# Will this change to a Trainium2 kernel pass its check?

The kernel runs 3 model parts in a row (gemma1b, dsv2, olmo1) on the 8 cores of one Trainium2 chip. It is written with Tile and Bass and kept as a source tree under src/, which a build step joins into one file. The check builds it, runs it in the instruction-level simulator with the race detector on, and compares the outputs with a reference. The source before the change passes.

## The change

~~~diff
--- a/src/common/kit.py
+++ b/src/common/kit.py
@@ -7,6 +7,7 @@
 from src.common.stream import Stream
 BF = mybir.dt.bfloat16
 F32 = mybir.dt.float32
+I32 = mybir.dt.int32
 ALU = mybir.AluOpType
 ACT = mybir.ActivationFunctionType
 X = mybir.AxisListType.X
--- a/src/common/stream.py
+++ b/src/common/stream.py
@@ -1,6 +1,8 @@
 from src.common.lanes import Mark
 def tiles(dram, k0, k1, p=128):
     return dram[p * k0 : p * k1, :].rearrange("(k p) c -> p k c", p=p)
+def columns(total, each):
+    return [slice(c, min(c + each, total)) for c in range(0, total, each)]
 class Stream:
     def __init__(self, k, depth=16):
         self.k, self.depth, self.count = k, depth, 0
--- a/src/dsv2/inputs.py
+++ b/src/dsv2/inputs.py
@@ -1,8 +1,8 @@
 import concourse.bass as bass
 from src.common.consts import Batch
 from src.common.kit import BF
-from src.common.stream import tiles
-from src.dsv2.config import FF, HIDDEN, PAD
+from src.common.stream import columns, tiles
+from src.dsv2.config import D, FF, HIDDEN, PAD
 def load_small(k):
     batch = Batch(k, k.pool, "dsv2_small")
     for name in ("cos", "sin"):
@@ -15,17 +15,18 @@
 def load_tiles(k, name, k0, k1, after=()):
     out = {"w_q": "d_wq_raw", "w_lift": "d_lift", "w_o": "d_wo"}[name]
     k.m.setdefault(("loaded", out), []).append(k.stream.load(k.sb[out][:, k0:k1, :], tiles(k.ins[f"dsv2_{name}"], k0, k1), after))
-def load_up(k, name, k0, k1, after):
-    out = k.sb[f"d_{name}"][:, FF * k0 : FF * k1].rearrange("p (k c) -> p k c", c=FF)
-    k.m.setdefault(f"d_{name}", []).append(k.stream.load(out, tiles(k.ins[f"dsv2_w_{name}"], k0, k1), after))
+def load_up(k, name, c, after):
+    out, c = k.sb[f"d_{name}"][:, 0 : FF * 16].rearrange("p (k c) -> p k c", c=FF), columns(FF, FF // 2)[c]
+    for k0 in (0, 8):
+        src = tiles(k.ins[f"dsv2_w_{name}"], k0, k0 + 8)[:, :, c]
+        k.m.setdefault(f"d_{name}", []).append(k.stream.load(out[:, k0 : k0 + 8, c], src, after))
 def pad(k, after):
     k.pool.wait(after)
     for name in ("d_gate", "d_up"):
         k.m["d_pad"] = k.pool.done(k.nc.gpsimd.memset(k.sb[name][:, 16 * FF : 16 * FF + PAD], 0.0))
-def load_down(k, k0, k1, after):
-    down, n, full = k.ins["dsv2_w_down"], HIDDEN[-1][1], min(k1, 5)
-    if k0 < full:
-        k.m.setdefault("d_down", []).append(k.stream.load(k.sb["d_down"][:, k0:full, :], tiles(down, k0, full), after))
-    if k1 == 6:
-        k.m.setdefault("d_down", []).append(k.stream.load(k.sb["d_down"][0:n, 5, :], down[640:684, :], after))
+def load_down(k, after):
+    down, n = k.ins["dsv2_w_down"], HIDDEN[-1][1]
+    for c in columns(D, 256):
+        k.m.setdefault("d_down", []).append(k.stream.load(k.sb["d_down"][:, 0:5, c], tiles(down, 0, 5)[:, :, c], after))
+    k.m["d_down"].append(k.stream.load(k.sb["d_down"][0:n, 5, :], down[640:684, :], after))
 
--- a/src/dsv2/lift.py
+++ b/src/dsv2/lift.py
@@ -2,7 +2,7 @@
 from src.common.norms import column_sums
 from src.common.ops import activate, mm, rsqrt, tt
 def _latents(k, g, j):
-    return k.sb[f"kvT{g}"][:, 0, 128 * j : 128 * j + 128]
+    return k.sb[f"kvT{g}"][:, 128 * j : 128 * j + 128]
 def latent_squares(k, g):
     k.m["lat_sq", g] = []
     for j in range(4):
--- a/src/dsv2/mlp.py
+++ b/src/dsv2/mlp.py
@@ -5,7 +5,7 @@
     (_, n), (h, c0), h0 = GROUPS[g], half(g), HIDDEN[j][0]
     k.pe.wait(k.m["d_pad"], k.m[w], k.m["xg", h], k.banks.free[bank])
     for kt in range(16):
-        t = mm(k, k.banks.acc(bank, 128, n), k.sb[w][:, FF * kt + h0 : FF * kt + h0 + 128], k.sb[f"xg{h}"][:, kt // 2, kt % 2, c0 : c0 + n],
+        t = mm(k, k.banks.acc(bank, 128, n), k.sb[w][:, FF * kt + h0 : FF * kt + h0 + 128], k.sb[f"xg{h}"][:, kt // 2, 128 * (kt % 2) + c0 : 128 * (kt % 2) + c0 + n],
                kt == 0, kt == 15, mark=kt == 15)
     return t
 def up_tile(k, g, j, banks):
@@ -36,16 +36,17 @@
     lane.wait(t)
     out = src[:, 4 * quad : 4 * quad + 4, i, :]
     e = k.banks.free[bank] = act_copy(k, out, y) if on_act else copy(k.dve, out, y)
-    if quad == 0:
-        k.m["d_y first", g] = e
-    else:
-        k.m["d_y", g, i] = k.exchange.scatter(sb[f"d_y_dst{g}"][:, :, i, :], src[:, :, i, :], "R p S t -> S p R t", after=[k.m["d_y first", g], e])
-def finish(k, g, i, bank):
+    k.m["d_y part", g, i, quad] = e
+    if i and quad:
+        parts = [k.m["d_y part", g, a, b] for a in (0, 1) for b in (0, 1)]
+        k.m["d_y", g] = k.exchange.scatter(sb[f"d_y_dst{g}"][:], src[:], "R p S i t -> S p R i t", after=parts)
+def finish(k, g, bank):
     sb, (c0, n) = k.sb, GROUPS[g]
-    y = k.banks.acc(bank, 128, n)
-    k.pe.wait(k.m["d_y", g, i], k.banks.free[bank])
+    y = k.banks.acc(bank, 128, 2 * n)
+    k.pe.wait(k.m["d_y", g], k.banks.free[bank])
     for r in range(8):
-        t = mm(k, y, k.c["ident"], sb[f"d_y_dst{g}"][:, r, i, :], r == 0, r == 7, mark=r == 7)
+        t = mm(k, y, k.c["ident"], sb[f"d_y_dst{g}"][:, r, :, :], r == 0, r == 7, mark=r == 7)
     k.dve.wait(t)
-    k.m["y1b", g, i] = k.banks.free[bank] = tt(k.dve, sb["y1b"][:, i, c0 : c0 + n], y, sb["x2"][:, i, c0 : c0 + n], ALU.add)
+    cols, y = slice(c0, c0 + n), y.rearrange("p (i t) -> p i t", i=2)
+    k.m["y1b", g] = k.banks.free[bank] = tt(k.dve, sb["y1b"][:, :, cols], y, sb["x2"][:, :, cols], ALU.add)
 
--- a/src/dsv2/out.py
+++ b/src/dsv2/out.py
@@ -1,5 +1,5 @@
 import concourse.bass as bass
-from src.common.kit import ALU, F32, X
+from src.common.kit import ALU, F32, I32, X
 from src.common.norms import over_tokens, squares
 from src.common.ops import copy, mm, rsqrt, tt
 from src.dsv2.config import YT
@@ -17,28 +17,28 @@
     shape = lambda a: a.rearrange("p (r o t) -> p r o t", r=8, o=1)
     dve.wait(k.m["d_out", g], k.m["gains"])
     for m in (0, 1):
-        x = sb[f"yT{g}"][:, :, bass.ds((k.dve_pid * 2 + m) % YT, 1), :]
+        x = sb[f"yr{g}"][:, :, bass.ds((k.dve_pid * 2 + m) % YT, 1), :]
         a = tt(dve, shape(sb["x2"][:, m, _cols(g)]), shape(k.banks.acc(bank, 128, 128, 128 * m)), x, ALU.add)
     k.banks.free[bank] = k.m["x2", g] = a
     dve.wait(a)
-    e = tt(dve, sb["xg_src"][:, g, :, :], sb["x2"][:, :, _cols(g)], over_tokens(k.g["d_m"], 128), ALU.mult)
-    before = [k.m["y0b", 2], k.m["y0_rows", 2].read if g else None]
-    k.m["xg", g] = k.exchange.gather(sb[f"xg{g}"][:], sb["xg_src"][:, g, :, :], "R p m t -> S p R m t", after=[e, *before])
+    e = tt(dve, sb["xg_src"][:, g, 0:256].rearrange("p (m t) -> p m t", m=2), sb["x2"][:, :, _cols(g)], over_tokens(k.g["d_m"], 128), ALU.mult)
+    k.m["xg_src", g] = e
     k.m["x2_sq", g] = squares(k, sb["x2"][:, :, _cols(g)], a, sb["x2_sq"][:, :, _cols(g)])
-def send_sums(k, g, bank):
-    sb, src = k.sb, k.sb.tiny(f"part_src{g}", [128, 1], F32)
-    sb.tiny(f"part{g}", [128, 8, 1], F32)
+def send(k, g, bank):
+    sb = k.sb
     k.pe.wait(k.m["x2_sq", g], k.m["ones"], k.banks.free[bank])
     for m in (0, 1):
         t = mm(k, k.banks.acc(bank, 128, 1), sb["x2_sq"][:, m, _cols(g)], sb["ones"][:, 0:1], m == 0, m == 1, mark=m == 1)
     k.dve.wait(t)
-    a = k.banks.free[bank] = copy(k.dve, src[:], k.banks.acc(bank, 128, 1))
-    k.m["part", g] = k.exchange.gather(sb[f"part{g}"][:], src[:], "R p c -> S p R c", after=[a])
+    a = k.banks.free[bank] = copy(k.dve, sb["xg_src"].bitcast(F32)[:, g, 128:129], k.banks.acc(bank, 128, 1))
+    before = [k.m["y0b", 2], k.m["y0_rows", 2].read if g else None]
+    k.m["xg", g] = k.exchange.gather(sb[f"xg{g}"].bitcast(I32)[:], sb["xg_src"].bitcast(I32)[:, g, :], "R p c -> S p R c", after=[a, k.m["xg_src", g], *before])
 def token_scales(k, g, bank):
     sb = k.sb
     total, scale = sb.tiny(f"x2_total{g}", [128, 1], F32), sb.tiny(f"x2_scale{g}", [128, 1], F32)
-    k.dve.wait(k.m["part", g])
-    a = k.dve.done(k.nc.vector.tensor_reduce(out=total[:], in_=sb[f"part{g}"][:].rearrange("p r c -> p c r"), axis=X, op=ALU.add))
+    k.dve.wait(k.m["xg", g])
+    parts = sb[f"xg{g}"].bitcast(F32)[:, :, 128:129].rearrange("p r c -> p c r")
+    a = k.dve.done(k.nc.vector.tensor_reduce(out=total[:], in_=parts, axis=X, op=ALU.add))
     k.act.wait(a, k.m["eps"])
     a = rsqrt(k, scale[:], scale[:], total[:], 1.0 / 2048, sb["eps"][:])
     k.pe.wait(a, k.m["ident_f"], k.banks.free[bank])
--- a/src/dsv2/plan.py
+++ b/src/dsv2/plan.py
@@ -6,18 +6,20 @@
         ("d_down", [128, 6, 2048], BF))
     row("C", 27264, ("d_wq_raw", [128, 16, 384], BF), ("d_wkv_raw", [128, 16, 192], BF))
     row("A", 0, ("d_gate", [128, 16 * FF + PAD], BF), ("d_up", [128, 16 * FF + PAD], BF))
-    at = row("D", 43712, *((f"yT{h}", [128, 8, 9, 16], BF) for h in (0, 1)), *((f"r{h}", [128, 8, 16], F32) for h in (0, 1)),
-             *((f"kvT{h}", [128, 2, 512], BF) for h in (0, 1)), *((f"kv_src{h}", [128, 2, 64], BF) for h in (0, 1)))
-    row("D", at, ("qn", [128, 2, 256], BF), ("q_raw", [128, 256], BF), ("q_rot", [128, 256], BF), ("d_t1", [128, 128], F32),
+    at = row("D", 43712, *((f"yr{h}", [128, 8, 11, 16], BF) for h in (0, 1)),
+             *((f"kvT{h}", [128, 512], BF) for h in (0, 1)), *((f"kv_src{h}", [128, 64], BF) for h in (0, 1)),
+             *((f"k_raw{h}", [128, 128], BF) for h in (0, 1)))
+    at = row("D", at, ("qn", [128, 2, 256], BF), ("q_raw", [128, 256], BF), ("q_rot", [128, 256], BF), ("d_t1", [128, 128], F32),
         ("d_t2", [128, 128], F32), ("d_cosT", [128, 256], BF), ("d_sinT", [128, 256], BF), ("d_mix_src", [128, 2, 128], BF),
-        ("k_rot", [128, 256], BF), ("kn", [128, 2, 256], BF), ("x2", [128, 2, 256], F32))
-    row("D", 60096, ("fold", [128, 384], F32))
+        ("k_rot", [128, 256], BF), ("kn", [128, 2, 256], BF), ("fold", [128, 384], F32))
+    assert at <= 60096
+    row("D", 60096, ("x2", [128, 2, 256], F32))
     row("D", 0, ("lat_sq0", [128, 4, 128], BF), ("lat_r0", [128, 128], F32), ("d_prob0", [128, 2, 128], F32), ("d_probn0", [128, 2, 128], BF),
         ("d_probT0", [128, 2, 128], BF), ("d_v", [128, 2, 256], BF), ("d_mix0", [128, 8, 2, 128], BF))
     row("D", 8704, ("lat_sq1", [128, 4, 128], BF), ("lat_r1", [128, 128], F32), ("d_probn1", [128, 2, 256], BF), ("d_probT1", [128, 2, 256], BF))
     row("D", 13312, ("d_mix1", [128, 8, 2, 128], BF))
-    row("D", 17408, ("xg1", [128, 8, 2, 128], BF), ("d_prob1", [128, 2, 256], F32))
-    row("D", 27136, ("xg0", [128, 8, 2, 128], BF), ("xg_src", [128, 2, 2, 128], BF))
+    row("D", 17408, ("xg1", [128, 8, 258], BF), ("d_prob1", [128, 2, 256], F32))
+    row("D", 27136, ("xg0", [128, 8, 258], BF), ("xg_src", [128, 2, 258], BF))
     row("D", 12288, ("x2_sq", [128, 2, 256], BF))
     row("D", 0, ("r2", [128, 256], F32), ("d_a", [128, 6, 128], BF))
     row("D", 3584, ("y1_tok", [128, 2, 256], BF), *((f"d_hid{g}", [128, 6, n], BF) for g, (_, n) in enumerate(GROUPS)), ("y1b", [128, 2, 256], BF))
--- a/src/dsv2/project.py
+++ b/src/dsv2/project.py
@@ -1,33 +1,36 @@
 import concourse.bass as bass
-from src.common.kit import ALU
+from src.common.kit import ALU, F32
 from src.common.ops import mm, tt
 from src.dsv2.config import YT
+def y_of(k, g):
+    return k.sb[f"yr{g}"][:, :, 0:9, :]
+def r_of(k, g):
+    return k.sb[f"yr{g}"].bitcast(F32)[:].rearrange("p r a b -> p r (a b)")[:, :, 72:88]
 def latents(k, g, bank):
-    sb, out, y = k.sb, k.banks.acc(bank, 128, 128), k.sb[f"yT{g}"]
-    k.pe.wait(k.m["yT", g], k.m["d_wkv"], k.banks.free[bank])
-    for part in (0, 1):
-        for kt in range(YT):
-            w = sb["d_wkv"][:, kt, 64 * part : 64 * part + 128]
-            t = mm(k, out[:, 64 * part : 64 * part + 64], w, y[:, bass.ds(k.pe_parity * 4, 4), kt, :], kt == 0, kt == YT - 1, mark=kt == YT - 1)
-    parity = k.dve_pid % 2
-    k.dve.wait(t, k.m["r", g])
-    for part in (0, 1):
-        r, shape = sb[f"r{g}"][:, bass.ds(parity * 4, 4), :], lambda a: a.rearrange("p (a b) -> p a b", a=4)
-        e = tt(k.dve, shape(sb[f"kv_src{g}"][:, part, :]), shape(out[:, 64 * part : 64 * part + 64]), r, ALU.mult)
-    k.banks.free[bank] = e
-    out = sb[f"kvT{g}"][:].rearrange("p f (r t) -> p f r t", r=8)
-    k.m["kvT", g] = k.exchange.gather(out, sb[f"kv_src{g}"][:], "R p f t -> S p f R t", after=[e])
+    sb, out, y = k.sb, k.banks.acc(bank, 128, 192), y_of(k, g)
+    k.pe.wait(k.m["yr", g], k.m["d_wkv"], k.banks.free[bank])
+    for kt in range(YT):
+        mm(k, out[:, 0:64], sb["d_wkv"][:, kt, 0:128], y[:, bass.ds(k.pe_parity * 4, 4), kt, :], kt == 0, kt == YT - 1)
+    for kt in range(YT):
+        t = mm(k, out[:, 64:192], sb["d_wkv"][:, kt, 64:192], y[:, :, kt, :], kt == 0, kt == YT - 1, mark=kt == YT - 1)
+    k.dve.wait(t, k.m["yr", g])
+    quarter = lambda a: a.rearrange("p (a b) -> p a b", a=4)
+    e = tt(k.dve, quarter(sb[f"kv_src{g}"][:]), quarter(out[:, 0:64]), r_of(k, g)[:, bass.ds(k.dve_pid % 2 * 4, 4), :], ALU.mult)
+    k.m["kvT", g] = k.exchange.gather(sb[f"kvT{g}"][:].rearrange("p (r t) -> p r t", r=8), sb[f"kv_src{g}"][:], "R p t -> S p R t", after=[e])
+    every = lambda a: a.rearrange("p (a b) -> p a b", a=8)
+    k.m["k_raw", g] = k.banks.free[bank] = tt(k.dve, every(sb[f"k_raw{g}"][64:128, :]), every(out[64:128, 64:192]), r_of(k, g)[64:128], ALU.mult)
 def _cols(g):
     return slice(128 * g, 128 * g + 128)
 def query_tile(k, g, part, bank):
     sb = k.sb
-    k.pe.wait(k.m["yT", g], k.m["d_wq"], k.banks.free[bank])
+    k.pe.wait(k.m["yr", g], k.m["d_wq"], k.banks.free[bank])
     for kt in range(YT):
-        t = mm(k, k.banks.acc(bank, 128, 128), sb["d_wq"][:, kt, 128 * part : 128 * part + 128], sb[f"yT{g}"][:, :, kt, :],
+        t = mm(k, k.banks.acc(bank, 128, 128), sb["d_wq"][:, kt, 128 * part : 128 * part + 128], y_of(k, g)[:, :, kt, :],
                kt == 0, kt == YT - 1, mark=kt == YT - 1)
-    k.dve.wait(t, k.m["r", g])
+    k.dve.wait(t, k.m["yr", g])
     out = sb["q_raw"][:, _cols(g)] if part == 2 else sb["qn"][:, part, _cols(g)]
-    e = tt(k.dve, out, k.banks.acc(bank, 128, 128), sb[f"r{g}"][:].rearrange("p a b -> p (a b)"), ALU.mult)
+    by_core = lambda a: a.rearrange("p (a b) -> p a b", a=8)
+    e = tt(k.dve, by_core(out), by_core(k.banks.acc(bank, 128, 128)), r_of(k, g), ALU.mult)
     k.m["query", g, part] = k.banks.free[bank] = e
 def _rotate(k, out, raw, ready, bank, g, swap, twice=None):
     sb, dve, acc = k.sb, k.dve, k.banks.acc(bank, 128, 256)
@@ -46,6 +49,6 @@
     k.m["q_rot", g] = _rotate(k, k.sb["q_rot"][:, _cols(g)], k.sb["q_raw"][:, _cols(g)], k.m["query", g, 2], bank, g, k.c["swap64"])
 def rotate_keys(k, g, bank):
     rows = slice(64, 128)
-    raw = k.sb[f"kvT{g}"][rows, 1, 0:128]
-    k.m["k_rot", g] = _rotate(k, k.sb["k_rot"][:, _cols(g)], raw, k.m["kvT", g], bank, g, k.c["swap_twice"][rows, :], k.c["twice"][rows, :])
+    raw = k.sb[f"k_raw{g}"][rows, :]
+    k.m["k_rot", g] = _rotate(k, k.sb["k_rot"][:, _cols(g)], raw, k.m["k_raw", g], bank, g, k.c["swap_twice"][rows, :], k.c["twice"][rows, :])
 
--- a/src/dsv2/rows.py
+++ b/src/dsv2/rows.py
@@ -1,7 +1,7 @@
 from src.common.ops import copy, turn
 def rows(k, tile, bank):
     sb, cols = k.sb, slice(128 * tile, 128 * tile + 128)
-    k.pe.wait([k.m["y1b", g, m] for g in ((0, 1), (2,))[tile] for m in (0, 1)], k.banks.free[bank])
+    k.pe.wait([k.m["y1b", g] for g in ((0, 1), (2,))[tile]], k.banks.free[bank])
     for m in (0, 1):
         t = turn(k, k.banks.turn(bank, 128, 128, 128 * m), sb["y1b"][:, m, cols], k.c["ident"], mark=True)
     k.dve.wait(t)
--- a/src/gemma1b/finish.py
+++ b/src/gemma1b/finish.py
@@ -1,4 +1,4 @@
-from src.common.kit import ALU, F32
+from src.common.kit import ALU, F32, I32
 from src.common.norms import squares, token_scale
 from src.common.ops import act_copy, tt, turn
 from src.gemma1b.config import EACH, KT
@@ -7,27 +7,30 @@
 def start(k, g, bank):
     y, ready = total(k, g, bank)
     k.banks.free[bank] = norm_start(k, g, y, ready, k.g["g_m2"])
+def y0_of(k, g):
+    return k.sb[f"yr_src{g}"][:, 0:9, :]
 def end(k, g, bank):
-    sb, y = k.sb, k.sb[f"y0b{g}"][:]
+    sb, y = k.sb, y0_of(k, g)
     a = norm_end(k, g, bank)
     k.dve.wait(a)
     k.m["y0b", g] = k.m["norm free", g % 2] = tt(k.dve, y, sb[f"yg{g % 2}"][:], sb["x1"][:, :, own(g)], ALU.add)
     if g < 2:
-        k.m["yT", g] = k.exchange.gather(sb[f"yT{g}"][:], y, "R p k t -> S p R k t", after=[k.m["y0b", g]])
         k.m["y0 sq", g] = squares(k, y, k.m["y0b", g], sb[f"nsq{g % 2}"][:])
-def send_scale(k, g, bank):
-    sb, name = k.sb, f"r_src{g}"
+def send(k, g, bank):
+    sb, src = k.sb, k.sb[f"yr_src{g}"]
     ones = [sb["twos"][:] if kt < 7 else sb["ones"][:] for kt in range(KT)]
     ready = [k.m["y0 sq", g], k.m["twos"]]
-    a = k.m["norm free", g % 2] = token_scale(k, sb[f"nsq{g % 2}"][:], ready, sb.tiny(name, [128, EACH], F32)[:], 2048, bank, ones)
-    k.m["r", g] = k.exchange.gather(sb[f"r{g}"][:], sb[name][:], "R p t -> S p R t", after=[a])
+    scale = src.bitcast(F32)[:].rearrange("p a b -> p (a b)")[:, 72:88]
+    a = k.m["norm free", g % 2] = token_scale(k, sb[f"nsq{g % 2}"][:], ready, scale, 2048, bank, ones)
+    k.m["yr", g] = k.exchange.gather(sb[f"yr{g}"].bitcast(I32)[:].rearrange("p r a b -> p r (a b)"), src.bitcast(I32)[:].rearrange("p a b -> p (a b)"),
+                                      "R p f -> S p R f", after=[a, k.m["y0b", g]])
 def rows(k, g, banks):
     sb, done, before = k.sb, [], k.m.get("y0 read")
     k.pe.wait(k.m["y0b", g])
     for b, k0, k1 in ((banks[0], 0, 5), (banks[1], 5, 9)):
         k.pe.wait(k.banks.free[b])
         for kt in range(k0, k1):
-            t = turn(k, k.banks.turn(b, EACH, 128, 128 * (kt - k0)), sb[f"y0b{g}"][:, kt, :], k.c["ident"], mark=kt == k1 - 1)
+            t = turn(k, k.banks.turn(b, EACH, 128, 128 * (kt - k0)), y0_of(k, g)[:, kt, :], k.c["ident"], mark=kt == k1 - 1)
         k.act.wait(t, before)
         e = k.banks.free[b] = act_copy(k, sb["y0_tok"][:, 128 * k0 : 128 * k1], k.banks.turn(b, EACH, 128 * (k1 - k0)))
         done.append(e)
--- a/src/gemma1b/inputs.py
+++ b/src/gemma1b/inputs.py
@@ -1,7 +1,7 @@
 import numpy as np
 import concourse.bass as bass
 from src.common.consts import NEVER, Batch, inline
-from src.common.stream import tiles
+from src.common.stream import columns, tiles
 from src.gemma1b.config import FF, GROUPS, HIDDEN, KT, PAD, WINDOW
 def masks():
     out = []
@@ -24,10 +24,10 @@
     out = k.sb[name][:, FF * k0 : FF * k1].rearrange("p (k c) -> p k c", c=FF)
     k.m.setdefault(name, []).append(k.stream.load(out, tiles(k.ins[f"gemma1b_{name}"], k0, k1), after))
 def load_down(k, k0, k1, after=()):
-    down, n = k.ins["gemma1b_w_down"], HIDDEN[-1][1]
-    full = min(k1, 6)
-    if k0 < full:
-        k.m.setdefault("w_down", []).append(k.stream.load(k.sb["w_down"][:, k0:full, :], tiles(down, k0, full), after))
+    down, n, full = k.ins["gemma1b_w_down"], HIDDEN[-1][1], min(k1, 6)
+    for c in columns(1152, 288):
+        if k0 < full:
+            k.m.setdefault("w_down", []).append(k.stream.load(k.sb["w_down"][:, k0:full, c], tiles(down, k0, full)[:, :, c], after))
     if k1 == 7:
         k.m.setdefault("w_down", []).append(k.stream.load(k.sb["w_down"][0:n, 6, :], down[768:864, :], after))
 def pad(k):
--- a/src/gemma1b/plan.py
+++ b/src/gemma1b/plan.py
@@ -18,7 +18,7 @@
     for slot in (0, 1):
         at = row("D", at, (f"nsq{slot}", [128, KT, EACH], BF), (f"yg{slot}", [128, KT, EACH], F32), (f"x1g{slot}", [128, KT, EACH], F32))
     for g in range(GROUPS):
-        at = row("D", at, (f"h_src{g}", [128, KT, EACH], BF), (f"y0b{g}", [128, KT, EACH], BF))
+        at = row("D", at, (f"h_src{g}", [128, KT, EACH], BF), (f"yr_src{g}", [128, KT + 2, EACH], BF))
     at = row("D", at, ("y0_tok", [16, 1152], BF))
     assert at <= 43712
     for g in range(GROUPS):
--- a/src/olmo1/project.py
+++ b/src/olmo1/project.py
@@ -10,7 +10,7 @@
     k.m["o_rot"] = stt(dve, sb.tiny("o_rot", [128, 128], BF)[:], k.c["swap128"], k.g["sin"], temp[:], ALU.mult, ALU.add)
     k.m["ones_f"] = k.pool.done(k.nc.gpsimd.memset(sb.tiny("ones_f", [128, 1], F32)[:], 1.0))
 def send(k):
-    k.m["y1T"] = k.exchange.gather(k.sb["y1T"][:], k.sb["y1b"][:, :, 0:48], "R p m t -> S p R m t", after=[k.m["y1b", 0, 0], k.m["y1b", 0, 1]])
+    k.m["y1T"] = k.exchange.gather(k.sb["y1T"][:], k.sb["y1b"][:, :, 0:48], "R p m t -> S p R m t", after=[k.m["y1b", 0]])
 def center(k, bank):
     sb, y = k.sb, k.sb["y1T"][:].rearrange("p r m t -> p (r m) t")
     mean, t = column_sums(k, bank, [y[:, j, :] for j in range(16)], sb["over2048"][:], [k.m["y1T"], k.m["over2048"]])
--- a/src/schedule.py
+++ b/src/schedule.py
@@ -68,29 +68,29 @@
     attend.scores(k, 1, 3)
     qkv.values(k, 2)
     turn_x.own_x(k, 6)
+    inputs.load_down(k, 0, 2, k.pe.last)
     attend.turn_probs(k, 0, 4)
     attend.turn_probs(k, 1, 5)
     attend.mix(k, 7)
 def gemma1b_out(k):
     consts.turn_gains(k, 6)
     fold.turn_tables(k, 7)
-    inputs.load_down(k, 0, 3, k.m["mix"])
+    d_inputs.load_kv(k, [k.m["mix"], k.m["kr", "q", 1], k.m["xo"]])
+    for k0 in (0, 8):
+        d_inputs.load_tiles(k, "w_q", k0, k0 + 8)
     out.w_o(k, 0)
     for g in range(3):
         out.residual(k, g, (1, 6, 7)[g], 0)
     act_tables.use(k, "gelu")
 def stream_for_dsv2(k):
     done = [k.m["x1", 2], k.m["y_attn"]]
-    inputs.load_down(k, 3, 7, k.m["hT", 0])
-    d_inputs.load_kv(k, [k.m["kr", "q", 1], k.m["xo"]])
-    for k0 in (0, 8):
-        d_inputs.load_tiles(k, "w_q", k0, k0 + 8)
+    inputs.load_down(k, 2, 7, k.m["hT", 0])
     d_inputs.load_tiles(k, "w_lift", 0, 4)
     d_inputs.load_tiles(k, "w_o", 0, 16)
     d_inputs.pad(k, done)
-    for name in ("gate", "up"):
-        for k0 in (0, 4, 8, 12):
-            d_inputs.load_up(k, name, k0, k0 + 4, done)
+    for half in (0, 1):
+        for name in ("gate", "up"):
+            d_inputs.load_up(k, name, half, done)
 UP = ((0, 2), (1, 3))
 def gemma1b_down(k, g, banks=(0, 1, 2)):
     for c in range(3):
@@ -99,28 +99,25 @@
     up = lambda g, j: mlp.up_tile(k, g, j, UP[j % 2])
     for j in range(7):
         up(0, j)
+        for i in {1: (0, 1), 2: (2, 3), 3: (4, 5), 4: (6, 7), 5: (8,)}.get(j, ()):
+            fold.fold_tile(k, "wkv", i)
+    fold.fold_tile(k, "wq", 0)
     gemma1b_down(k, 0, (4, 5, 6))
-    for i in range(5):
-        fold.fold_tile(k, "wkv", i)
-    up(1, 0), up(1, 1)
-    for i in range(5, 9):
-        fold.fold_tile(k, "wkv", i)
-    up(1, 2)
-    act_tables.use(k, "exp")
+    for j in range(3):
+        up(1, j)
+        fold.fold_tile(k, "wq", 2 * j + 1), fold.fold_tile(k, "wq", 2 * j + 2)
+    act_tables.use(k, "exp")
+    up(1, 3)
     finish.start(k, 0, 7)
-    up(1, 3)
+    up(1, 4)
     finish.end(k, 0, 4)
-    up(1, 4)
-    finish.send_scale(k, 0, 5)
+    up(1, 5)
+    finish.send(k, 0, 5)
     act_tables.use(k, "gelu")
-    fold.fold_tile(k, "wq", 0), fold.fold_tile(k, "wq", 1)
-    up(1, 5)
-    fold.fold_tile(k, "wq", 2), fold.fold_tile(k, "wq", 3)
     up(1, 6)
+    fold.fold_tile(k, "wq", 7), fold.fold_tile(k, "wq", 8)
     act_tables.use(k, "exp")
     gemma1b_down(k, 1)
-    for i in range(4, 9):
-        fold.fold_tile(k, "wq", i)
     fold.fold_lift(k)
 def queries(k, g, banks):
     for part, bank in zip((2, 0, 1), banks):
@@ -130,6 +127,7 @@
     late = lambda j: mlp.late_tile(k, 2, j, UP[j % 2])
     project.latents(k, 0, 4)
     queries(k, 0, (5, 6, 7))
+    project.rotate_keys(k, 0, 4)
     late(0)
     finish.start(k, 1, 4)
     lift.latent_squares(k, 0)
@@ -138,8 +136,7 @@
     lift.keys(k, 0, 0, 6)
     lift.keys(k, 0, 1, 7)
     lift.latent_scales(k, 0, 4)
-    finish.send_scale(k, 1, 5)
-    project.rotate_keys(k, 0, 4)
+    finish.send(k, 1, 5)
     lift.values(k, 0, 5)
     lift.scale_keys(k, 0, 0, 6)
     lift.scale_keys(k, 0, 1, 7)
@@ -154,6 +151,7 @@
     late(5)
     project.latents(k, 1, 4)
     queries(k, 1, (5, 6, 7))
+    project.rotate_keys(k, 1, 4)
     late(6)
     act_tables.use(k, "gelu")
     mlp.late_act(k, 2)
@@ -163,7 +161,6 @@
     lift.keys(k, 1, 0, 6)
     lift.keys(k, 1, 1, 7)
     lift.latent_scales(k, 1, 4)
-    project.rotate_keys(k, 1, 3)
     lift.values(k, 1, 5)
     lift.scale_keys(k, 1, 0, 6)
     lift.scale_keys(k, 1, 1, 7)
@@ -176,15 +173,14 @@
     finish.end(k, 2, 3)
     d_out.residual(k, 0, 4)
     d_attend.turn_probs(k, 1, 0, 5)
+    d_out.send(k, 0, 0)
     d_attend.turn_probs(k, 1, 1, 4)
-    d_out.send_sums(k, 0, 0)
     d_attend.mix(k, 1, 0, 6)
     d_attend.mix(k, 1, 1, 7)
     finish.rows(k, 2, (2, 3))
     o_project.prepare(k)
 def stream_for_olmo1(k):
-    for k0 in (0, 2, 4):
-        d_inputs.load_down(k, k0, k0 + 2, k.m["folded"])
+    d_inputs.load_down(k, k.m["folded"])
     k.m["kT free"] = k.m["up done", 2]
     for c in (0, 1):
         o_inputs.load_keys(k, c, [k.m["query", 1, 1], k.m["down", 2]])
@@ -206,7 +202,7 @@
     d_out.w_o(k, 1, 4)
     d_out.residual(k, 1, 4)
     up(0, 3), up(0, 4)
-    d_out.send_sums(k, 1, 5)
+    d_out.send(k, 1, 5)
     up(0, 5)
     act_tables.use(k, "silu")
     d_mlp.act(k, 0)
@@ -216,8 +212,7 @@
     up(1, 1)
     turn_keys(k, (4, 5), 2, 3)
     up(1, 2)
-    for i in (0, 1):
-        d_mlp.finish(k, 0, i, 6 + i)
+    d_mlp.finish(k, 0, 6)
     o_project.send(k)
     up(1, 3)
     turn_keys(k, (4, 5), 4, 5)
@@ -246,8 +241,7 @@
     o_attend.turn_scores(k, 4, 5, 6)
     up(2, 3)
     o_attend.softmax(k, 5, 6)
-    for i in (0, 1):
-        d_mlp.finish(k, 1, i, 7)
+    d_mlp.finish(k, 1, 7)
     rows.rows(k, 0, 7)
     up(2, 4)
     o_attend.turn_probs(k, 5, 6)
@@ -261,8 +255,7 @@
     down(2, 1, 2, 3)
     for name, arrival in (("y0_rows0", k.m["y0_rows", 0]), ("y0_rows1", k.m["y0_rows", 1]), ("y0_rows2", k.m["y0_rows", 2]), ("y1_all0", k.m["y1_rows", 0])):
         k.finished.output(k.sp, name, arrival)
-    for i in (0, 1):
-        d_mlp.finish(k, 2, i, 6 + i)
+    d_mlp.finish(k, 2, 6)
     rows.rows(k, 1, 5)
 def run(k):
     gemma1b_attention(k)
~~~

## Review

The change moves tiles in row D, merges exchanges and reorders loads. Which files make up src/, so that the memory plans can be located?

~~~text
$ wc -l src/*
    1 src/NAME
  206 src/build.py
    3 src/common/act_tables.py
   35 src/common/arena.py
   10 src/common/banks.py
   71 src/common/consts.py
   28 src/common/exchange.py
   17 src/common/finished.py
   33 src/common/kit.py
   29 src/common/lanes.py
   23 src/common/norms.py
   28 src/common/ops.py
   21 src/common/softmax.py
   16 src/common/stream.py
    7 src/common/warm.py
   28 src/dsv2/attend.py
    8 src/dsv2/config.py
   42 src/dsv2/fold.py
   30 src/dsv2/inputs.py
   37 src/dsv2/lift.py
   50 src/dsv2/mlp.py
   47 src/dsv2/out.py
   26 src/dsv2/plan.py
   50 src/dsv2/project.py
    9 src/dsv2/rows.py
   35 src/gemma1b/attend.py
    9 src/gemma1b/config.py
   35 src/gemma1b/finish.py
   49 src/gemma1b/inputs.py
   61 src/gemma1b/mlp.py
   43 src/gemma1b/out.py
   28 src/gemma1b/plan.py
   57 src/gemma1b/qkv.py
   18 src/gemma1b/tables.py
   45 src/gemma1b/turn_x.py
   32 src/main.py
   57 src/olmo1/attend.py
    3 src/olmo1/config.py
   14 src/olmo1/inputs.py
   14 src/olmo1/keys.py
   19 src/olmo1/out.py
   15 src/olmo1/plan.py
   46 src/olmo1/project.py
  278 src/schedule.py
 1713 total
~~~

The listing gave src/gemma1b/plan.py as 28 lines. Which gemma tiles lie in row D, and how much room do the wider yr_src tiles have below the limit 43712?

~~~text
$ cat -n src/gemma1b/plan.py | sed -n '1,28p'
1	from src.common.kit import BF, F32
2	from src.gemma1b.config import EACH, FF, GROUPS, KT, OWN, PAD
3	BLOCK = 8704
4	def place(k):
5	    row = k.sb.row
6	    row("A", 0, ("x_tok", [128, 3, 1152], BF), ("xT", [128, 9, 384], BF), ("w_k", [128, 9, 256], BF), ("w_v", [128, 9, 256], BF),
7	        ("w_q", [128, 9, 256], BF), ("w_o", [128, 8, 1152], BF))
8	    row("B", 0, ("w_gate", [128, KT * FF + PAD], BF), ("w_up", [128, KT * FF + PAD], BF), ("w_down", [128, 7, 1152], BF))
9	    row("C", 22656, ("junk", [128, 3, 1152], BF), ("x48", [48, 1152], BF))
10	    at = row("D", 0, ("mask", [128, 2, 384], BF), ("cos", [128, 3, 128], BF), ("sin", [128, 3, 128], BF), ("head_gains", [1, 512], BF),
11	             ("ck", [128, 3, 256], F32), ("sk", [128, 3, 256], F32), ("cq", [128, 2, 256], F32), ("sq", [128, 2, 256], F32),
12	             ("kT", [128, 2, 384], BF), ("qT", [128, 2, 192], BF), ("v", [128, 3, 256], BF), ("t1", [128, 2, 256], F32),
13	             ("t2", [128, 2, 256], F32), ("kr", [128, 2, 256], BF), ("prob", [128, 2, 384], F32), ("probn", [128, 2, 384], BF),
14	             ("probT", [128, 3, 192], BF))
15	    at = row("D", at, ("mix_src", [128, 8, 2, 24], BF), ("mix", [128, 8, 2, 24], BF), ("cos_q", [128, 2, 128], BF), ("sin_q", [128, 2, 128], BF))
16	    assert at <= 32768
17	    at = row("D", 32768, ("xo", [128, KT, OWN], BF), ("x1", [128, KT, OWN], F32))
18	    for slot in (0, 1):
19	        at = row("D", at, (f"nsq{slot}", [128, KT, EACH], BF), (f"yg{slot}", [128, KT, EACH], F32), (f"x1g{slot}", [128, KT, EACH], F32))
20	    for g in range(GROUPS):
21	        at = row("D", at, (f"h_src{g}", [128, KT, EACH], BF), (f"y0b{g}", [128, KT, EACH], BF))
22	    at = row("D", at, ("y0_tok", [16, 1152], BF))
23	    assert at <= 43712
24	    for g in range(GROUPS):
25	        row("D", BLOCK * g, (f"hT{g}", [128, 8, KT, EACH], BF), (f"hid{g}", [128, 7, 128], BF), (f"y_src{g}", [128, 8, KT, EACH], BF),
26	            (f"y_dst{g}", [128, 8, KT, EACH], BF))
27	    row("D", BLOCK * 2 + 2304 + 1792, ("gate2", [128, 7, 128], BF))
28	    row("D", BLOCK * GROUPS, ("act1", [128, 2, 128], BF))
~~~

The listing gave src/olmo1/plan.py as 15 lines. Which olmo tiles lie over the dsv2 tiles that the change moves?

~~~text
$ cat -n src/olmo1/plan.py | sed -n '1,15p'
1	from src.common.kit import BF, F32
2	def place(k):
3	    row = k.sb.row
4	    row("B", 0, ("o_kT", [128, 96, 128], BF), ("o_w", [128, 16, 768], BF))
5	    row("B", 24576 + 8192, ("y2_all", [48, 8, 256], BF))
6	    row("C", 0, ("o_keys", [128, 2, 16, 128], BF))
7	    at = row("C", 0, ("o_v0", [128, 64, 128], BF), ("y1T", [128, 8, 2, 48], BF), ("o_c", [128, 16, 48], BF), ("o_sq", [128, 16, 48], BF),
8	             ("o_mix", [128, 8, 2, 48], BF))
9	    assert at <= 22656
10	    row("D", 43712, ("o_v1", [128, 32, 128], BF), ("o_wo", [128, 16, 256], BF))
11	    at = row("D", 40960, ("o_e", [96, 128], F32), ("o_p", [96, 128], BF), ("o_pT", [128, 96], BF), ("o_qk", [128, 4, 48], BF),
12	             ("o_vT", [128, 96], F32), ("o_q", [128, 96], BF), ("o_qxk", [128, 96], F32))
13	    assert at <= 43712
14	    row("D", 25600, ("o_cg", [128, 16, 48], BF))
15	    row("D", 31232, ("o_s", [128, 96], F32))
~~~

The plans give these hazards. xg0 grows to 4128 bytes at D 27136, so it now ends at 31264 and runs over o_s at 31232; xg1 ends at 21536, over y_src2 and gate2 at 21504; y0_tok now reaches 42464, over o_vT at 42304; o_v1 and o_wo cover moved tiles. What does src/schedule.py run before the olmo scores?

~~~text
$ cat -n src/schedule.py | sed -n '161,240p'
161	    lift.latent_squares(k, 1)
162	    gemma1b_down(k, 2)
163	    lift.keys(k, 1, 0, 6)
164	    lift.keys(k, 1, 1, 7)
165	    lift.latent_scales(k, 1, 4)
166	    project.rotate_keys(k, 1, 3)
167	    lift.values(k, 1, 5)
168	    lift.scale_keys(k, 1, 0, 6)
169	    lift.scale_keys(k, 1, 1, 7)
170	    d_out.w_o(k, 0, 4)
171	    d_attend.scores(k, 1, 0, 6)
172	    d_attend.scores(k, 1, 1, 7)
173	    finish.rows(k, 0, (0, 1))
174	    finish.start(k, 2, 2)
175	    finish.rows(k, 1, (0, 1))
176	    finish.end(k, 2, 3)
177	    d_out.residual(k, 0, 4)
178	    d_attend.turn_probs(k, 1, 0, 5)
179	    d_attend.turn_probs(k, 1, 1, 4)
180	    d_out.send_sums(k, 0, 0)
181	    d_attend.mix(k, 1, 0, 6)
182	    d_attend.mix(k, 1, 1, 7)
183	    finish.rows(k, 2, (2, 3))
184	    o_project.prepare(k)
185	def stream_for_olmo1(k):
186	    for k0 in (0, 2, 4):
187	        d_inputs.load_down(k, k0, k0 + 2, k.m["folded"])
188	    k.m["kT free"] = k.m["up done", 2]
189	    for c in (0, 1):
190	        o_inputs.load_keys(k, c, [k.m["query", 1, 1], k.m["down", 2]])
191	    for i in range(3):
192	        for k0 in (0, 8):
193	            o_inputs.load_projection(k, i, k0, k0 + 8, ())
194	def turn_keys(k, banks, *halves):
195	    for n in halves:
196	        o_keys.turn_half(k, n // 2, n % 2, banks[n % 2], n % 2 == 1)
197	        if n % 2 and n // 2 < 4:
198	            o_inputs.load_keys(k, n // 2 + 2, k.m["keys read", n // 2])
199	def dsv2_mlp_and_olmo1(k):
200	    up = lambda g, j: d_mlp.up_tile(k, g, j, UP[j % 2])
201	    def down(g, *quads, banks=(0, 1, 2, 3)):
202	        for n in quads:
203	            d_mlp.down(k, g, n // 2, n % 2, banks[n], n % 2 == 1)
204	    d_out.token_scales(k, 0, 5)
205	    up(0, 0), up(0, 1), up(0, 2)
206	    d_out.w_o(k, 1, 4)
207	    d_out.residual(k, 1, 4)
208	    up(0, 3), up(0, 4)
209	    d_out.send_sums(k, 1, 5)
210	    up(0, 5)
211	    act_tables.use(k, "silu")
212	    d_mlp.act(k, 0)
213	    up(1, 0)
214	    down(0, 0, 1, 2, 3, banks=(4, 5, 6, 7))
215	    turn_keys(k, (4, 5), 0, 1)
216	    up(1, 1)
217	    turn_keys(k, (4, 5), 2, 3)
218	    up(1, 2)
219	    for i in (0, 1):
220	        d_mlp.finish(k, 0, i, 6 + i)
221	    o_project.send(k)
222	    up(1, 3)
223	    turn_keys(k, (4, 5), 4, 5)
224	    up(1, 4)
225	    up(1, 5)
226	    d_mlp.act(k, 1)
227	    act_tables.use(k, "exp")
228	    o_project.center(k, 4)
229	    d_out.token_scales(k, 1, 5)
230	    up(2, 0)
231	    down(1, 0, 1)
232	    for i in range(3):
233	        o_project.project(k, i, 5)
234	    o_project.token_scales(k, 4)
235	    down(1, 2, 3)
236	    turn_keys(k, (6, 7), 6, 7)
237	    o_project.rotate(k, 4, 5)
238	    turn_keys(k, (6, 7), 8, 9)
239	    up(2, 1)
240	    turn_keys(k, (6, 7), 10, 11)
~~~

The overlap of o_s with the last 32 bytes of xg0 is the first hazard to decide. Which lines of src/olmo1/attend.py write o_s, and which marks do they wait for?

~~~text
$ cat -n src/olmo1/attend.py | sed -n '1,57p'
1	from src.common.kit import ACT, ALU, F32
2	from src.common.ops import activate, copy, mm, rowmax, ts, tt, turn
3	from src.olmo1.config import PAIRS, SCALE
4	def scores(k, first, last, bank):
5	    k.pe.wait(k.m["o_q"], k.m["o_kT"], k.banks.free[bank] if first == 0 else None)
6	    for pair in range(first, last):
7	        k.m["o_S"] = mm(k, k.banks.acc(bank, 128, 1, pair), k.sb["o_kT"][:, pair, :], k.sb["o_q"][:, pair : pair + 1], True, True, mark=pair == last - 1)
8	def turn_scores(k, s_bank, bank, new_bank):
9	    sb = k.sb
10	    k.dve.wait(k.m["o_S"])
11	    a = k.banks.free[s_bank] = copy(k.dve, sb["o_s"][:], k.banks.acc(s_bank, 128, PAIRS))
12	    k.pe.wait(k.m["o_qxk"], k.m["ones_f"], k.banks.free[new_bank])
13	    k.m["o_new"] = mm(k, k.banks.acc(new_bank, PAIRS, 1), sb["o_qxk"][:], sb["ones_f"][:], True, True, mark=True)
14	    k.pe.wait(a, k.m["ident_f"], k.banks.free[bank])
15	    k.m["o_s"] = turn(k, k.banks.acc(bank, PAIRS, 128), sb["o_s"][:], sb["ident_f"][:], mark=True)
16	def softmax(k, bank, new_bank):
17	    sb, dve = k.sb, k.dve
18	    s, new = k.banks.acc(bank, PAIRS, 128), k.banks.acc(new_bank, PAIRS, 1)
19	    top, e_new, total, w = (sb.tiny(f"o_{n}", [PAIRS, 1], F32) for n in ("top", "e_new", "total", "w_new"))
20	    dve.wait(k.m["o_s"], k.m["o_new"])
21	    a = rowmax(k, top[:], s)
22	    dve.wait(a)
23	    a = tt(dve, top[:], top[:], new, ALU.max)
24	    dve.wait(a)
25	    a = ts(dve, top[:], top[:], -SCALE, ALU.mult)
26	    k.act.wait(a)
27	    activate(k, sb["o_e"][:], s, ACT.Exp, scale=SCALE, bias=top[:], accum=total[:])
28	    a = activate(k, e_new[:], new, ACT.Exp, scale=SCALE, bias=top[:])
29	    k.banks.free[bank] = k.banks.free[new_bank] = a
30	    dve.wait(a)
31	    a = tt(dve, total[:], total[:], e_new[:], ALU.add)
32	    dve.wait(a)
33	    a = dve.done(k.nc.vector.reciprocal(total[:], total[:]))
34	    dve.wait(a)
35	    k.m["o_p"] = ts(dve, sb["o_p"][:], sb["o_e"][:], total[:], ALU.mult)
36	    k.m["o_w_new"] = tt(dve, w[:], e_new[:], total[:], ALU.mult)
37	def turn_probs(k, bank, new_bank):
38	    sb = k.sb
39	    k.pe.wait(k.m["o_p"], k.banks.free[bank])
40	    t = turn(k, k.banks.turn(bank, 128, PAIRS), sb["o_p"][:], k.c["ident"][0:PAIRS, 0:PAIRS], mark=True)
41	    k.dve.wait(t)
42	    k.m["o_pT"] = k.banks.free[bank] = copy(k.dve, sb["o_pT"][:], k.banks.turn(bank, 128, PAIRS))
43	    k.pe.wait(k.m["o_w_new"], k.banks.free[new_bank])
44	    w = k.banks.acc(new_bank, 128, PAIRS)
45	    t = mm(k, w, sb["o_w_new"][:].to_broadcast([PAIRS, 128]), sb["ident_f"][0:PAIRS, 0:PAIRS], True, True, mark=True)
46	    k.dve.wait(t, k.m["o_vT"], k.m["o_qxk"])
47	    k.m["o_new v"] = k.banks.free[new_bank] = tt(k.dve, sb["o_qxk"][:], sb["o_vT"][:], w, ALU.mult)
48	def mix(k, first, last, bank):
49	    sb, out = k.sb, k.banks.acc(bank, 128, PAIRS)
50	    k.pe.wait(k.m["o_pT"], k.m["o_v"], k.banks.free[bank] if first == 0 else None)
51	    for pair in range(first, last):
52	        v = sb["o_v0"][:, pair, :] if pair < 64 else sb["o_v1"][:, pair - 64, :]
53	        t = mm(k, out[:, pair : pair + 1], v, sb["o_pT"][:, pair : pair + 1], True, True, mark=pair == last - 1)
54	    if last == PAIRS:
55	        k.dve.wait(k.m["o_new v"], t)
56	        a = k.banks.free[bank] = tt(k.dve, sb["o_q"][:], out, sb["o_qxk"][:], ALU.add)
57	        k.m["o_mix"] = k.exchange.gather(sb["o_mix"][:].rearrange("p r h b -> p r (h b)"), sb["o_q"][:], "R p f -> S p R f", after=[a])
~~~

o_s is written on DVE after it waits for o_S of PE. The tail of src/schedule.py was not shown yet: does any up of group 1, which reads xg0, come after turn_scores, and what waits have the o_v1 and o_wo loads?

~~~text
$ cat -n src/schedule.py | sed -n '240,278p'
240	    turn_keys(k, (6, 7), 10, 11)
241	    for part in (2, 3, 4, 5, 0, 1):
242	        o_inputs.load_values(k, part, [k.m["d_out", 1], k.m["xg", 1], k.m["keys read", 5] if part == 0 else None])
243	    o_inputs.load_wo(k, ())
244	    o_attend.scores(k, 0, 96, 4)
245	    up(2, 2)
246	    o_attend.turn_scores(k, 4, 5, 6)
247	    up(2, 3)
248	    o_attend.softmax(k, 5, 6)
249	    for i in (0, 1):
250	        d_mlp.finish(k, 1, i, 7)
251	    rows.rows(k, 0, 7)
252	    up(2, 4)
253	    o_attend.turn_probs(k, 5, 6)
254	    o_attend.mix(k, 0, 96, 4)
255	    up(2, 5)
256	    act_tables.use(k, "silu")
257	    d_mlp.act(k, 2)
258	    o_out.w_o(k, 4)
259	    down(2, 0)
260	    o_out.rows(k, 5)
261	    down(2, 1, 2, 3)
262	    for name, arrival in (("y0_rows0", k.m["y0_rows", 0]), ("y0_rows1", k.m["y0_rows", 1]), ("y0_rows2", k.m["y0_rows", 2]), ("y1_all0", k.m["y1_rows", 0])):
263	        k.finished.output(k.sp, name, arrival)
264	    for i in (0, 1):
265	        d_mlp.finish(k, 2, i, 6 + i)
266	    rows.rows(k, 1, 5)
267	def run(k):
268	    gemma1b_attention(k)
269	    gemma1b_out(k)
270	    stream_for_dsv2(k)
271	    gemma1b_mlp(k)
272	    dsv2_attention(k)
273	    stream_for_olmo1(k)
274	    dsv2_mlp_and_olmo1(k)
275	    k.finished.output(k.pool, "y2_all", k.m["y2_rows"])
276	    k.finished.output(k.pool, "y1_all1", k.m["y1_rows", 1])
277	    k.pool.wait(k.exchange.all_read)
278	    k.finished.end()
~~~

The tail showed turn_scores on line 246, after up(1, 5) of line 225, and the values loads waiting for d_out 1 and xg 1, with keys read 5 added for part 0. o_vT at 42304 now shares bytes with the end of y0_tok. Which engine writes o_vT and the tiles around it in src/olmo1/project.py, and after which waits?

~~~text
$ cat -n src/olmo1/project.py | sed -n '1,46p'
1	from src.common.kit import ALU, BF, F32
2	from src.common.norms import column_sums, over_tiles, over_tokens, squares
3	from src.common.ops import copy, mm, rsqrt, stt, ts, tt
4	def prepare(k):
5	    sb, dve = k.sb, k.dve
6	    temp = sb.tiny("o_rot_t", [128, 128], F32)
7	    dve.wait(k.m["consts"], k.m["gains"])
8	    a = ts(dve, temp[:], k.c["ident"], k.g["cos"], ALU.mult)
9	    dve.wait(a)
10	    k.m["o_rot"] = stt(dve, sb.tiny("o_rot", [128, 128], BF)[:], k.c["swap128"], k.g["sin"], temp[:], ALU.mult, ALU.add)
11	    k.m["ones_f"] = k.pool.done(k.nc.gpsimd.memset(sb.tiny("ones_f", [128, 1], F32)[:], 1.0))
12	def send(k):
13	    k.m["y1T"] = k.exchange.gather(k.sb["y1T"][:], k.sb["y1b"][:, :, 0:48], "R p m t -> S p R m t", after=[k.m["y1b", 0, 0], k.m["y1b", 0, 1]])
14	def center(k, bank):
15	    sb, y = k.sb, k.sb["y1T"][:].rearrange("p r m t -> p (r m) t")
16	    mean, t = column_sums(k, bank, [y[:, j, :] for j in range(16)], sb["over2048"][:], [k.m["y1T"], k.m["over2048"]])
17	    k.dve.wait(k.m["y1T"], t)
18	    k.m["o_c"] = k.banks.free[bank] = tt(k.dve, sb["o_c"][:], y, over_tiles(mean, 16), ALU.subtract)
19	    k.dve.wait(k.m["o_c"])
20	    k.m["o_cg"] = tt(k.dve, sb["o_cg"][:], sb["o_c"][:], over_tokens(k.g["o_a"], 48), ALU.mult)
21	    k.m["o_sq"] = squares(k, sb["o_c"][:], k.m["o_c"], sb["o_sq"][:])
22	def project(k, i, bank):
23	    out = k.banks.acc(bank, 128, 288).rearrange("p (t b) -> p t b", t=6)
24	    k.pe.wait(k.m["o_cg"], k.m["o_w", i], k.banks.free[bank] if i == 0 else None)
25	    for part in (2 * i, 2 * i + 1):
26	        for j in range(16):
27	            k.m["o_qkv"] = mm(k, out[:, part, :], k.sb["o_w"][:, j, 128 * part : 128 * part + 128], k.sb["o_cg"][:, j, :], j == 0, j == 15, mark=j == 15)
28	def token_scales(k, bank):
29	    sb = k.sb
30	    scale = sb.tiny("o_scale", [128, 48], F32)
31	    var, t = column_sums(k, bank, [sb["o_sq"][:, j, :] for j in range(16)], sb["over2048"][:], [k.m["o_sq"]])
32	    k.act.wait(t)
33	    k.m["o_scale"] = k.banks.free[bank] = rsqrt(k, scale[:], scale[:], var, 1.0, sb["eps"][:])
34	def rotate(k, bank, qkv_bank):
35	    sb, dve = k.sb, k.dve
36	    qkv = k.banks.acc(qkv_bank, 128, 288).rearrange("p (t b) -> p t b", t=6)
37	    dve.wait(k.m["o_qkv"], k.m["o_scale"])
38	    a = tt(dve, sb["o_qk"][:], qkv[:, 0:4, :], over_tiles(sb["o_scale"][:], 4), ALU.mult)
39	    k.m["o_vT"] = k.banks.free[qkv_bank] = tt(dve, sb["o_vT"][:].rearrange("p (h b) -> p h b", h=2), qkv[:, 4:6, :], over_tiles(sb["o_scale"][:], 2), ALU.mult)
40	    k.pe.wait(a, k.m["o_rot"], k.banks.free[bank])
41	    rot = k.banks.acc(bank, 128, 192)
42	    t = mm(k, rot, sb["o_rot"][:], sb["o_qk"][:].rearrange("p a b -> p (a b)"), True, True, mark=True)
43	    dve.wait(t)
44	    k.m["o_q"] = copy(dve, sb["o_q"][:], rot[:, 0:96])
45	    dve.wait(k.m["o_q"])
46	    k.m["o_qxk"] = k.banks.free[bank] = tt(dve, sb["o_qxk"][:], sb["o_q"][:], rot[:, 96:192], ALU.mult)
~~~

The xg gather now also carries the part sums, and residual writes xg_src on DVE before send. Does src/dsv2/out.py hold another reader of part or xg?

~~~text
$ cat -n src/dsv2/out.py | sed -n '1,47p'
1	import concourse.bass as bass
2	from src.common.kit import ALU, F32, X
3	from src.common.norms import over_tokens, squares
4	from src.common.ops import copy, mm, rsqrt, tt
5	from src.dsv2.config import YT
6	def _cols(g):
7	    return slice(128 * g, 128 * g + 128)
8	def w_o(k, g, bank):
9	    sb = k.sb
10	    k.pe.wait(k.m["d_mix", g], k.m["loaded", "d_wo"], k.banks.free[bank])
11	    for m in (0, 1):
12	        for j in range(16):
13	            k.m["d_out", g] = mm(k, k.banks.acc(bank, 128, 128, 128 * m), sb["d_wo"][:, j, 128 * m : 128 * m + 128],
14	                                 sb[f"d_mix{g}"][:, j // 2, j % 2, :], j == 0, j == 15, mark=j == 15)
15	def residual(k, g, bank):
16	    sb, dve = k.sb, k.dve
17	    shape = lambda a: a.rearrange("p (r o t) -> p r o t", r=8, o=1)
18	    dve.wait(k.m["d_out", g], k.m["gains"])
19	    for m in (0, 1):
20	        x = sb[f"yT{g}"][:, :, bass.ds((k.dve_pid * 2 + m) % YT, 1), :]
21	        a = tt(dve, shape(sb["x2"][:, m, _cols(g)]), shape(k.banks.acc(bank, 128, 128, 128 * m)), x, ALU.add)
22	    k.banks.free[bank] = k.m["x2", g] = a
23	    dve.wait(a)
24	    e = tt(dve, sb["xg_src"][:, g, :, :], sb["x2"][:, :, _cols(g)], over_tokens(k.g["d_m"], 128), ALU.mult)
25	    before = [k.m["y0b", 2], k.m["y0_rows", 2].read if g else None]
26	    k.m["xg", g] = k.exchange.gather(sb[f"xg{g}"][:], sb["xg_src"][:, g, :, :], "R p m t -> S p R m t", after=[e, *before])
27	    k.m["x2_sq", g] = squares(k, sb["x2"][:, :, _cols(g)], a, sb["x2_sq"][:, :, _cols(g)])
28	def send_sums(k, g, bank):
29	    sb, src = k.sb, k.sb.tiny(f"part_src{g}", [128, 1], F32)
30	    sb.tiny(f"part{g}", [128, 8, 1], F32)
31	    k.pe.wait(k.m["x2_sq", g], k.m["ones"], k.banks.free[bank])
32	    for m in (0, 1):
33	        t = mm(k, k.banks.acc(bank, 128, 1), sb["x2_sq"][:, m, _cols(g)], sb["ones"][:, 0:1], m == 0, m == 1, mark=m == 1)
34	    k.dve.wait(t)
35	    a = k.banks.free[bank] = copy(k.dve, src[:], k.banks.acc(bank, 128, 1))
36	    k.m["part", g] = k.exchange.gather(sb[f"part{g}"][:], src[:], "R p c -> S p R c", after=[a])
37	def token_scales(k, g, bank):
38	    sb = k.sb
39	    total, scale = sb.tiny(f"x2_total{g}", [128, 1], F32), sb.tiny(f"x2_scale{g}", [128, 1], F32)
40	    k.dve.wait(k.m["part", g])
41	    a = k.dve.done(k.nc.vector.tensor_reduce(out=total[:], in_=sb[f"part{g}"][:].rearrange("p r c -> p c r"), axis=X, op=ALU.add))
42	    k.act.wait(a, k.m["eps"])
43	    a = rsqrt(k, scale[:], scale[:], total[:], 1.0 / 2048, sb["eps"][:])
44	    k.pe.wait(a, k.m["ident_f"], k.banks.free[bank])
45	    t = mm(k, k.banks.acc(bank, 128, 128), scale[:].to_broadcast([128, 128]), sb["ident_f"][:], True, True, mark=True)
46	    k.dve.wait(t)
47	    k.m["r2", g] = k.banks.free[bank] = copy(k.dve, sb["r2"][:, _cols(g)], k.banks.acc(bank, 128, 128))
~~~

The wkv fold tiles now run between the up tiles of gemma group 0. Which banks, waits and tiles do up_tile, late_tile and down_part of src/gemma1b/mlp.py use?

~~~text
$ cat -n src/gemma1b/mlp.py | sed -n '1,61p'
1	from src.common.kit import ACT, ALU
2	from src.common.ops import act_copy, activate, copy, mm, tt
3	from src.gemma1b.config import EACH, FF, HIDDEN, KT
4	def up_tile(k, g, j, banks):
5	    sb, pe, (h0, size), slot = k.sb, k.pe, HIDDEN[j], j % 2
6	    for w, bank in zip(("w_gate", "w_up"), banks):
7	        pe.wait(k.m["hT", g], k.m[w], k.m["pad"], k.banks.free[bank])
8	        for kt in range(KT):
9	            t = mm(k, k.banks.acc(bank, 128, 128), sb[w][:, FF * kt + h0 : FF * kt + h0 + 128], sb[f"hT{g}"][:, :, kt, :],
10	                   kt == 0, kt == KT - 1, mark=kt == KT - 1)
11	        if w == "w_gate":
12	            k.act.wait(t, k.m.get(("act1 free", slot)))
13	            a = k.banks.free[bank] = activate(k, sb["act1"][0:size, slot, :], k.banks.acc(bank, size, 128), ACT.Gelu_apprx_tanh)
14	    k.dve.wait(a, t)
15	    e = tt(k.dve, sb[f"hid{g}"][0:size, j, :], sb["act1"][0:size, slot, :], k.banks.acc(banks[1], size, 128), ALU.mult)
16	    k.banks.free[banks[1]] = k.m["act1 free", slot] = k.m["hid", g, j] = e
17	def late_tile(k, g, j, banks):
18	    sb, (h0, size) = k.sb, HIDDEN[j]
19	    for w, bank, out in (("w_gate", banks[0], sb["gate2"]), ("w_up", banks[1], sb[f"hid{g}"])):
20	        k.pe.wait(k.m["hT", g], k.banks.free[bank])
21	        for kt in range(KT):
22	            t = mm(k, k.banks.acc(bank, 128, 128), sb[w][:, FF * kt + h0 : FF * kt + h0 + 128], sb[f"hT{g}"][:, :, kt, :],
23	                   kt == 0, kt == KT - 1, mark=kt == KT - 1)
24	        k.dve.wait(t)
25	        k.m["late", g] = k.banks.free[bank] = copy(k.dve, out[0:size, j, :], k.banks.acc(bank, size, 128))
26	    k.m["up done", g] = t
27	def late_act(k, g):
28	    sb, size = k.sb, HIDDEN[-1][1]
29	    parts = ((slice(0, 128), slice(0, 6)), (slice(0, size), slice(6, 7)))
30	    k.act.wait(k.m["late", g])
31	    for rows, tiles in parts:
32	        a = activate(k, sb["gate2"][rows, tiles, :], sb["gate2"][rows, tiles, :], ACT.Gelu_apprx_tanh)
33	    k.dve.wait(a)
34	    for rows, tiles in parts:
35	        hid = sb[f"hid{g}"][rows, tiles, :]
36	        e = tt(k.dve, hid, sb["gate2"][rows, tiles, :], hid, ALU.mult)
37	    for j in range(len(HIDDEN)):
38	        k.m["hid", g, j] = e
39	def down_part(k, g, c, bank, on_act):
40	    sb, pe = k.sb, k.pe
41	    y = k.banks.acc(bank, 128, 384).rearrange("p (m s t) -> p m s t", m=3, s=8)
42	    pe.wait(k.m["w_down"], k.banks.free[bank])
43	    for m in range(3 * c, 3 * c + 3):
44	        for j, (_, size) in enumerate(HIDDEN):
45	            pe.wait(k.m["hid", g, j])
46	            t = mm(k, k.banks.acc(bank, 128, 128, 128 * (m - 3 * c)), sb["w_down"][0:size, j, 128 * m : 128 * m + 128], sb[f"hid{g}"][0:size, j, :],
47	                   j == 0, j == 6, mark=j == 6)
48	    lane = k.act if on_act else k.dve
49	    lane.wait(t)
50	    out = sb[f"y_src{g}"][:, :, 3 * c : 3 * c + 3, :].rearrange("p s m t -> p m s t")
51	    e = k.banks.free[bank] = act_copy(k, out, y) if on_act else copy(k.dve, out, y)
52	    k.m["y part", g, c] = e
53	    if c == 2:
54	        k.m["down", g] = t
55	        k.m["y", g] = k.exchange.scatter(sb[f"y_dst{g}"][:], sb[f"y_src{g}"][:], "R p S k t -> S p R k t", after=[k.m["y part", g, i] for i in range(3)])
56	def total(k, g, bank):
57	    y = k.banks.acc(bank, 128, KT * EACH)
58	    k.pe.wait(k.m["y", g], k.banks.free[bank])
59	    for r in range(8):
60	        t = mm(k, y, k.c["ident"], k.sb[f"y_dst{g}"][:, r, :, :], r == 0, r == 7, mark=r == 7)
61	    return y.rearrange("p (k t) -> p k t", k=KT), t
~~~

d_prob1 moves to D 21536 to 23584 over y_src2 and gate2, and k_rot is made earlier. Which waits guard the writes of d_prob1 and the reads of k_rot in src/dsv2/attend.py?

~~~text
$ cat -n src/dsv2/attend.py | sed -n '1,28p'
1	from src.common.ops import act_copy, copy, mm, turn
2	from src.common.softmax import row_softmax
3	from src.dsv2.config import SCALE
4	def scores(k, g, h, bank):
5	    sb, rot, keys, q = k.sb, slice(64 * h, 64 * h + 64), 128 * (g + 1), slice(128 * g, 128 * g + 128)
6	    k.pe.wait([(k.m["kn", i, h], k.m["k_rot", i]) for i in range(g + 1)], k.m["query", g, h], k.m["q_rot", g], k.banks.free[bank])
7	    s = k.banks.acc(bank, 128, keys)
8	    mm(k, s, sb["qn"][:, h, q], sb["kn"][:, h, 0:keys], True, False)
9	    mm(k, s, sb["q_rot"][rot, q], sb["k_rot"][rot, 0:keys], False, False)
10	    t = mm(k, s[:, keys - 128 : keys], k.c["ident"], k.c["tri"], False, True, mark=True)
11	    k.act.wait(k.m["y", 2].read if g else None)
12	    k.m["d_prob", g, h], k.banks.free[bank] = row_softmax(k, f"d{g}{h}", [(s, sb[f"d_prob{g}"][:, h, :], sb[f"d_probn{g}"][:, h, :])], t, SCALE)
13	def turn_probs(k, g, h, bank):
14	    sb = k.sb
15	    k.pe.wait(k.m["d_prob", g, h], k.banks.free[bank])
16	    for b in range(g + 1):
17	        t = turn(k, k.banks.turn(bank, 128, 128, 128 * b), sb[f"d_probn{g}"][:, h, 128 * b : 128 * b + 128], k.c["ident"], mark=b == g)
18	    k.dve.wait(t)
19	    k.m["d_probT", g, h] = k.banks.free[bank] = copy(k.dve, sb[f"d_probT{g}"][:, h, :], k.banks.turn(bank, 128, 128 * (g + 1)))
20	def mix(k, g, h, bank):
21	    sb, out = k.sb, k.banks.acc(bank, 128, 128)
22	    k.pe.wait(k.m["d_probT", g, h], [k.m["d_v", i] for i in range(g + 1)], k.banks.free[bank])
23	    for b in range(g + 1):
24	        t = mm(k, out, sb["d_v"][:, b, 128 * h : 128 * h + 128], sb[f"d_probT{g}"][:, h, 128 * b : 128 * b + 128], b == 0, b == g, mark=b == g)
25	    k.act.wait(t, k.m["d_mix", 0].read if g else None)
26	    e = k.banks.free[bank] = act_copy(k, sb["d_mix_src"][:, h, :], out)
27	    if h:
28	        k.m["d_mix", g] = k.exchange.gather(sb[f"d_mix{g}"][:], sb["d_mix_src"][:], "R p h t -> S p R h t", after=[e, k.m["y0b", 2] if g else None])
~~~

The change imports the name D from src/dsv2/config.py. Does that file define D, and as what?

~~~text
$ cat -n src/dsv2/config.py | sed -n '1,8p'
1	TOKENS, D, FF = 256, 2048, 684
2	YT = 9
3	SCALE = 0.093819419
4	HIDDEN = [(128 * j, min(128, FF - 128 * j)) for j in range(6)]
5	PAD = 128 * 6 - FF
6	GROUPS = ((0, 48), (48, 80), (128, 128))
7	def half(g):
8	    return divmod(GROUPS[g][0], 128)
~~~

src/dsv2/config.py defines D as 2048 on line 1. The change splits the rope rows from kvT into the local tile k_raw, which is right where each core holds the same rope columns of d_wkv. Does load_kv in src/dsv2/inputs.py load the same rope columns on each core, as k_raw requires?

~~~text
$ cat -n src/dsv2/inputs.py | sed -n '1,30p'
1	import concourse.bass as bass
2	from src.common.consts import Batch
3	from src.common.kit import BF
4	from src.common.stream import tiles
5	from src.dsv2.config import FF, HIDDEN, PAD
6	def load_small(k):
7	    batch = Batch(k, k.pool, "dsv2_small")
8	    for name in ("cos", "sin"):
9	        batch.load(k.sb.tiny(f"d_{name}", [128, 2, 32], BF)[:], k.ins[f"dsv2_{name}"].rearrange("(i p) c -> p i c", p=128))
10	    k.m["dsv2_small"] = batch.mark()
11	def load_kv(k, after=()):
12	    kv, raw = tiles(k.ins["dsv2_w_kv"], 0, 16), k.sb["d_wkv_raw"]
13	    k.m["d_wkv_raw"] = [k.stream.load(raw[:, :, 0:128], kv[:, :, bass.ds((k.sp_pid // 2) * 128, 128)], after),
14	                        k.stream.load(raw[:, :, 128:192], kv[:, :, 512:576])]
15	def load_tiles(k, name, k0, k1, after=()):
16	    out = {"w_q": "d_wq_raw", "w_lift": "d_lift", "w_o": "d_wo"}[name]
17	    k.m.setdefault(("loaded", out), []).append(k.stream.load(k.sb[out][:, k0:k1, :], tiles(k.ins[f"dsv2_{name}"], k0, k1), after))
18	def load_up(k, name, k0, k1, after):
19	    out = k.sb[f"d_{name}"][:, FF * k0 : FF * k1].rearrange("p (k c) -> p k c", c=FF)
20	    k.m.setdefault(f"d_{name}", []).append(k.stream.load(out, tiles(k.ins[f"dsv2_w_{name}"], k0, k1), after))
21	def pad(k, after):
22	    k.pool.wait(after)
23	    for name in ("d_gate", "d_up"):
24	        k.m["d_pad"] = k.pool.done(k.nc.gpsimd.memset(k.sb[name][:, 16 * FF : 16 * FF + PAD], 0.0))
25	def load_down(k, k0, k1, after):
26	    down, n, full = k.ins["dsv2_w_down"], HIDDEN[-1][1], min(k1, 5)
27	    if k0 < full:
28	        k.m.setdefault("d_down", []).append(k.stream.load(k.sb["d_down"][:, k0:full, :], tiles(down, k0, full), after))
29	    if k1 == 6:
30	        k.m.setdefault("d_down", []).append(k.stream.load(k.sb["d_down"][0:n, 5, :], down[640:684, :], after))
~~~

Line 14 of src/dsv2/inputs.py loads columns 512 to 576 with no core index, so each core has the same rope columns. The library broadcast and bitcast code was not read. Does the changed kernel pass the check?

## Verdict

1. The change merges exchanges (yr, xg, d_y), keeps rope rows local, moves D tiles and issues loads earlier.
2. xg0 now ends at 27136+4128=31264, over o_s at 31232. DVE writes o_s after o_S; on PE that follows up(1, 5), the last schedule reader of xg0. Token_scales(0) is earlier on DVE, and ACT waits for its reduce and PE for ACT before o_S. This hazard is closed.
3. xg1 ends at 21536, over y_src2 at 21504. Its send waits for y0b 2 and follows w_o(1), which needs d_mix 1 from each core. This hazard is closed.
4. y0_tok ends at 42464, over o_vT at 42304. DVE waits for xg 1, sent after y0_rows 2 read, before rotate writes o_vT. This hazard is closed.
5. o_v1 and o_wo cover moved tiles; load_values still waits for d_out 1 and xg 1, after residual read yr1. x2 begins at 60096, the end of o_wo.
6. Rope columns 512:576 are loaded alike on each core, so k_raw equals the old gathered rows.
7. The bitcast views in the library stay open, likely harmless. The heaviest risk, step 3, is ordered.

Forecast: passes.

## The check

~~~text
tile_stack_gemma1b_dsv2_olmo1.py: 42 modules, 1556 lines
Relative error of output 0 in the simulator: 4.993e-03
Relative error of output 1 in the simulator: 6.614e-03
Relative error of output 2 in the simulator: 7.559e-03
1 passed
~~~

## What the pass rests on

The check passed, with the largest relative error 7.559e-03. The change now sends d_y once for both i, so the send rests on its list of four part marks. Which engine copies each quarter of d_y_src in down of src/dsv2/mlp.py, and does another wait order the DVE copies before the scatter?

~~~text
$ cat -n src/dsv2/mlp.py | sed -n '1,52p'
1	from src.common.kit import ACT, ALU
2	from src.common.ops import act_copy, activate, copy, mm, tt
3	from src.dsv2.config import FF, GROUPS, HIDDEN, half
4	def _product(k, g, j, w, bank):
5	    (_, n), (h, c0), h0 = GROUPS[g], half(g), HIDDEN[j][0]
6	    k.pe.wait(k.m["d_pad"], k.m[w], k.m["xg", h], k.banks.free[bank])
7	    for kt in range(16):
8	        t = mm(k, k.banks.acc(bank, 128, n), k.sb[w][:, FF * kt + h0 : FF * kt + h0 + 128], k.sb[f"xg{h}"][:, kt // 2, 128 * (kt % 2) + c0 : 128 * (kt % 2) + c0 + n],
9	               kt == 0, kt == 15, mark=kt == 15)
10	    return t
11	def up_tile(k, g, j, banks):
12	    sb, (c0, n), size = k.sb, GROUPS[g], HIDDEN[j][1]
13	    for w, bank, out in (("d_gate", banks[0], sb["d_a"]), ("d_up", banks[1], sb[f"d_hid{g}"])):
14	        t = _product(k, g, j, w, bank)
15	        k.dve.wait(t, k.m["r2", half(g)[0]], k.m.get("d_a free"))
16	        k.m["d_ab", g] = k.banks.free[bank] = tt(k.dve, out[0:size, j, 0:n], k.banks.acc(bank, size, n), sb["r2"][0:size, c0 : c0 + n], ALU.mult)
17	def act(k, g):
18	    sb, n, size = k.sb, GROUPS[g][1], HIDDEN[-1][1]
19	    parts = ((slice(0, 128), slice(0, 5)), (slice(0, size), slice(5, 6)))
20	    k.act.wait(k.m["d_ab", g])
21	    for rows, tiles in parts:
22	        s = activate(k, sb["d_a"][rows, tiles, 0:n], sb["d_a"][rows, tiles, 0:n], ACT.Silu)
23	    k.dve.wait(s)
24	    for rows, tiles in parts:
25	        hid = sb[f"d_hid{g}"][rows, tiles, :]
26	        k.m["d_hid", g] = k.m["d_a free"] = tt(k.dve, hid, sb["d_a"][rows, tiles, 0:n], hid, ALU.mult)
27	def down(k, g, i, quad, bank, on_act):
28	    sb, n, src = k.sb, GROUPS[g][1], k.sb[f"d_y_src{g}"]
29	    y = k.banks.acc(bank, 128, 4 * n).rearrange("p (s t) -> p s t", s=4)
30	    k.pe.wait(k.m["d_down"], k.m["d_hid", g], k.banks.free[bank])
31	    for s in range(4):
32	        m = 2 * (4 * quad + s) + i
33	        for j, (_, size) in enumerate(HIDDEN):
34	            t = mm(k, y[:, s, :], sb["d_down"][0:size, j, 128 * m : 128 * m + 128], sb[f"d_hid{g}"][0:size, j, :], j == 0, j == 5, mark=j == 5)
35	    lane = k.act if on_act else k.dve
36	    lane.wait(t)
37	    out = src[:, 4 * quad : 4 * quad + 4, i, :]
38	    e = k.banks.free[bank] = act_copy(k, out, y) if on_act else copy(k.dve, out, y)
39	    k.m["d_y part", g, i, quad] = e
40	    if i and quad:
41	        parts = [k.m["d_y part", g, a, b] for a in (0, 1) for b in (0, 1)]
42	        k.m["d_y", g] = k.exchange.scatter(sb[f"d_y_dst{g}"][:], src[:], "R p S i t -> S p R i t", after=parts)
43	def finish(k, g, bank):
44	    sb, (c0, n) = k.sb, GROUPS[g]
45	    y = k.banks.acc(bank, 128, 2 * n)
46	    k.pe.wait(k.m["d_y", g], k.banks.free[bank])
47	    for r in range(8):
48	        t = mm(k, y, k.c["ident"], sb[f"d_y_dst{g}"][:, r, :, :], r == 0, r == 7, mark=r == 7)
49	    k.dve.wait(t)
50	    cols, y = slice(c0, c0 + n), y.rearrange("p (i t) -> p i t", i=2)
51	    k.m["y1b", g] = k.banks.free[bank] = tt(k.dve, sb["y1b"][:, :, cols], y, sb["x2"][:, :, cols], ALU.add)
~~~

Lines 35 to 42 of src/dsv2/mlp.py answered it: quad 0 is copied on DVE, quad 1 on ACT, as src/schedule.py passes n % 2 == 1, each lane waiting for its own PE mark, and the four marks are what the scatter waits for. No other wait on DVE stands in those lines. Does the kernel fail when the two DVE marks are left out?

The merged d_y scatter in src/dsv2/mlp.py reads all of d_y_src, whose quad 0 pieces are copied by DVE and whose quad 1 pieces by ACT. The four marks in parts make Pool wait for both lanes. ACT waits for PE and not for DVE here, so with the quad 1 marks alone nothing in these lines orders the DVE copies before the scatter reads the same bytes. The kernel should then fail as a data race between a DVE write of d_y_src and the scatter's read.

~~~diff
--- a/src/dsv2/mlp.py
+++ b/src/dsv2/mlp.py
@@ -38,7 +38,7 @@
     e = k.banks.free[bank] = act_copy(k, out, y) if on_act else copy(k.dve, out, y)
     k.m["d_y part", g, i, quad] = e
     if i and quad:
-        parts = [k.m["d_y part", g, a, b] for a in (0, 1) for b in (0, 1)]
+        parts = [k.m["d_y part", g, a, b] for a in (0, 1) for b in (1,)]
         k.m["d_y", g] = k.exchange.scatter(sb[f"d_y_dst{g}"][:], src[:], "R p S i t -> S p R i t", after=parts)
 def finish(k, g, bank):
     sb, (c0, n) = k.sb, GROUPS[g]
~~~

Data race: the race detector likely stops the run with RaceCondition on d_y_src0, between a DVE copy of a quad 0 piece and the read by the d_y scatter of group 0.

~~~text
tile_stack_gemma1b_dsv2_olmo1.py: 42 modules, 1556 lines
E   concourse.bass_interp.WorkerRaceCondition: Worker process crashed during simulation: 1 (exit code 1), 2 (exit code 1), 3 (exit code 1), 4 (exit code 1), 5 (exit code 1), 6 (exit code 1), 7 (exit code 1), 8 (exit code 1)
E   Worker 1 raised bass_rust.RaceCondition: Single-core race (core 0)
E   READ(timed_kernel/d_y_src0_208) without proper synchronization with prior op WRITE(timed_kernel/d_y_src0_208) which is DVE instruction #236, but this READ is only synchronized with DVE instructions through #233.
E   Prior Instruction I-2812 : DVE TensorCopy wait:S[lane_pe]>=191 out=[dt.bfloat16@timed_kernel/d_y_src0_208_set:[[768, 128], [96, 4], [1, 48]]] in=[dt.float32@bank4_set:[[512, 128], [1, 192]]]  update:S[lane_dve]++1 layer=timed_kernel
E   Current Instruction I-2892 :  PL RemoteDMABroadcastHostgenTriggerAnt wait:S[lane_act]>=119 out=[dt.bfloat16@timed_kernel/d_y_dst0_211_set:[[768, 128], [1, 768]]] in=[dt.bfloat16@timed_kernel/d_y_src0_208_set:[[768, 128], [1, 768]]] contiguous_bytes=192 remote_sem=166 remote_sem_name=arrived19 local_sem_update=SyncUpdate(sync_type='semaphore', id=167, ant_name='read19', update_mode='sem-add-imm', update_value=16, update_reg=None) src_stride_d=192 src_stride_i=262144 src_stride_j=0 dst_stride_s=192 dst_stride_i=262144 dst_stride_j=0 dim_i=128 dim_j=1 dst_shared=False cce=0 cce_dtype=0 replica_group_size=8 port_peer_only=False  layer=timed_kernel
E   Prior WRITE AP: PhysicalAccessPattern(ap=[[768, 128], [96, 4], [1, 48]], offset=0, dtype=dt.bfloat16, dynamic_ap_info=None, memref='timed_kernel/d_y_src0_208', memsetref='timed_kernel/d_y_src0_208_set', shape_register=None, bass_ap=None)
E   Current READ AP: PhysicalAccessPattern(ap=[[768, 128], [1, 96]], offset=0, dtype=dt.bfloat16, dynamic_ap_info=None, memref='timed_kernel/d_y_src0_208', memsetref='timed_kernel/d_y_src0_208_set', shape_register=None, bass_ap=None)
E   Shadow view of prior WRITE:1750
E   Shadow view of current READ:1827
E   Prior Instruction Traceback:
E     File "test_sim_stack_gemma1b_dsv2_olmo1.py", line 1161, in test_tile_stack_gemma1b_dsv2_olmo1
E       _rtest()
E     File "test_sim_stack_gemma1b_dsv2_olmo1.py", line 867, in test_tile_stack_gemma1b_dsv2_olmo1
E       _ret = tile_stack_gemma1b_dsv2_olmo1_kernel(tc, ins, outs)
E     File "src/main.py:25, in tile_stack_gemma1b_dsv2_olmo1_kernel
E       schedule__run(k)
E     File "src/schedule.py:267, in schedule__run
E       schedule__dsv2_mlp_and_olmo1(k)
E     File "src/schedule.py:210, in schedule__dsv2_mlp_and_olmo1
E       down(0, 0, 1, 2, 3, banks=(4, 5, 6, 7))
E     File "src/schedule.py:199, in down
E       dsv2_mlp__down(k, g, n // 2, n % 2, banks[n], n % 2 == 1)
E     File "src/dsv2/mlp.py:38, in dsv2_mlp__down
E       e = k.banks.free[bank] = common_ops__act_copy(k, out, y) if on_act else common_ops__copy(k.dve, out, y)
E     File "src/common/ops.py:26, in common_ops__copy
E       return lane.done(lane.eng.tensor_copy(out=out, in_=a))
E   Current Instruction Traceback:
E     File "test_sim_stack_gemma1b_dsv2_olmo1.py", line 1161, in test_tile_stack_gemma1b_dsv2_olmo1
E       _rtest()
E     File "test_sim_stack_gemma1b_dsv2_olmo1.py", line 867, in test_tile_stack_gemma1b_dsv2_olmo1
E       _ret = tile_stack_gemma1b_dsv2_olmo1_kernel(tc, ins, outs)
E     File "src/main.py:25, in tile_stack_gemma1b_dsv2_olmo1_kernel
E       schedule__run(k)
E     File "src/schedule.py:267, in schedule__run
E       schedule__dsv2_mlp_and_olmo1(k)
E     File "src/schedule.py:210, in schedule__dsv2_mlp_and_olmo1
E       down(0, 0, 1, 2, 3, banks=(4, 5, 6, 7))
E     File "src/schedule.py:199, in down
E       dsv2_mlp__down(k, g, n // 2, n % 2, banks[n], n % 2 == 1)
E     File "src/dsv2/mlp.py:42, in dsv2_mlp__down
...
E     File "concourse/bass.py", line 830, in remote_dma_broadcast_einops
E   caused by RuntimeError: in instruction I-2892: OpDebugInfo(OpDebugInfoData { op_name: None, tensorizer_id: None, filename: Some("tile_stack_gemma1b_dsv2_olmo1.py"), lineno: Some(93), bass_funcname: Some("common_exchange__Exchange._send"), kernel_name: Some("test_tile_stack_gemma1b_dsv2_olmo1:timed_kernel"), 
E   (The other workers' errors are in this exception's `raised`, and on stderr.)
1 failed
~~~

## Why

In src/dsv2/mlp.py the change sends d_y_src of a group for both values of i in one scatter. DVE copies the quad 0 pieces and ACT the quad 1 pieces, and Pool waits for all four marks in parts before it triggers the scatter. That version passed. With the quad 1 marks alone, the trigger waited for lane_act, and worker 1 raised RaceCondition on d_y_src0: the scatter's read was synchronized with DVE through #233, while the conflicting copy was #236. The runs do not isolate the other hazards, such as xg0 over o_s or xg1 over y_src2. To carry away: where DVE and ACT each filled part of d_y_src, the scatters held with Pool waiting for both lanes, and the merged one failed with ACT's marks alone.

Read before the verdict: src/gemma1b/plan.py:1-28, src/olmo1/plan.py:1-15, src/schedule.py:161-240, src/olmo1/attend.py:1-57, src/schedule.py:240-278, src/olmo1/project.py:1-46, src/dsv2/out.py:1-47, src/gemma1b/mlp.py:1-61, src/dsv2/attend.py:1-28, src/dsv2/config.py:1-8, src/dsv2/inputs.py:1-30.
